# Will this change to a Trainium2 kernel pass its check?

The kernel runs 3 model parts in a row (amd135, samvit, qwen05) on the 8 cores of one Trainium2 chip. It is written with Tile and Bass and kept as a source tree under src/, which a build step joins into one file. The check builds it, runs it in the instruction-level simulator with the race detector on, and compares the outputs with a reference. The source before the change passes.

## The change

~~~diff
--- a/src/amd135/attend.py
+++ b/src/amd135/attend.py
@@ -33,5 +33,5 @@
     softmax.mixed(k, 3 * r + 2, 2, 12 * r + 12)
     for g in range(GROUPS):
         for w in range(WINDOWS):
-            softmax.weights(k, 12 * r + 4 * g + w, columns.width(w))
+            softmax.weights(k, 12 * r + 4 * g + w, 128 - 32 * w, 32 if w == 1 else 0)
 
--- a/src/amd135/columns.py
+++ b/src/amd135/columns.py
@@ -2,7 +2,7 @@
 from src.common import softmax
 from src.common.pe import add
 HALVES = (slice(0, 64), slice(64, 128))
-PARTS = {0: [(0, 128)], 1: [(32, 64), (64, 128)], 2: [(64, 128)], 3: [(96, 128)]}
+FIRST = (0, 0, 64, 96)
 def scores(k, r, g, w):
     t, s, pe = k.t, k.s, k.pe
     m, n = 12 * r + 4 * g + w, 128 - 32 * w
@@ -27,7 +27,8 @@
     last.then_inc(s.st, 1)
 def values(k, r, g, w):
     t, s, pe = k.t, k.s, k.pe
-    m, n = 12 * r + 4 * g + w, 128 - 32 * w
+    m, lo = 12 * r + 4 * g + w, FIRST[w]
+    n = 128 - lo
     pe.wait_ge(s.ex, m + 1)
     if w == 0:
         pe.wait_ge(s.va, r + 1)
@@ -39,13 +40,9 @@
             hl = 2 * hd + a
             v0 = 65 * (4 * g + hl)
             for u in range(2):
-                for lo, hi in PARTS[w]:
-                    at = hd * 2 * n + u * n + lo - 32 * w
-                    lhsT = t.pT[:, m % 3, a, at : at + hi - lo]
-                    first = w == 0 and hl == 0 and u == 0
-                    out = t.bank(3)[lo:hi, 65 * hl : 65 * hl + 65]
-                    last = add(pe, out, lhsT, t.vg[:, 2 * w + u, v0 : v0 + 65], start=first, stop=w == 3 and hl == 3 and u == 1)
+                at = (2 * hd + u) * n
+                out = t.bank(3)[lo:128, 65 * hl : 65 * hl + 65]
+                first, end = w == 0 and hl == 0 and u == 0, w == 3 and hl == 3 and u == 1
+                last = add(pe, out, t.pT[:, m % 4, a, at : at + n], t.vg[:, 2 * w + u, v0 : v0 + 65], start=first, stop=end)
     last.then_inc(s.pvd, 1)
-def width(w):
-    return 4 * (128 - 32 * w)
 
--- a/src/common/arena.py
+++ b/src/common/arena.py
@@ -32,12 +32,12 @@
     ("mE", [2, 6], BF, None),
     ("mL", [6], BF, None),
     ("mT", [3, P], BF, None),
-    ("pT", [3, 2, 512], BF, None),
+    ("pT", [4, 2, 512], BF, None),
     ("rs4", [3, 4], F32, None),
     ("mix", [768], BF, None),
     ("mixT", [6, P], BF, None),
-    ("sg", [2, 512], BF, None),
-    ("hid", [2, 768], BF, None),
+    ("sg", [2, 512], BF, "@pT"),
+    ("hid", [2, 768], BF, "@pT+4096"),
     ("hidT", [24, P], BF, None),
     ("stat", [16], F32, None),
     ("lnst", [16], F32, None),
@@ -78,13 +78,14 @@
     ("yb", [7, 16], BF, "@pT+3904"),
     ("yo", [896], BF, "@pT+4160"),
     ("tabA", [384], F32, "@hidT"),
-    ("tabT", [640], F32, "@ra"),
     ("tabB", [512], F32, "@hidT+1536"),
     ("tq", [1], F32, "@hidT+3584"),
     ("vrow", [P], BF, "@hidT+3648"),
     ("cs2", [2, 32], BF, "@hidT+3904"),
     ("knock", [16], BF, "@hidT+4096"),
     ("knocks", [8, 16], BF, "@hidT+4160"),
+    ("tabT", [640], F32, "@ring+110592"),
+    ("vrow2", [P], BF, "@ring+113152"),
 ]
 BANKS = 8
 class Arena:
--- a/src/common/consts.py
+++ b/src/common/consts.py
@@ -2,11 +2,9 @@
 from concourse import bass
 from src.common.kinds import ALU, BF, CORES, F32, NEG, P
 VECS = [
-    ("amd135_g_a", 0, 0, 6), ("amd135_g_m", 0, 6, 6), ("amd135_g_a", 1, 12, 6), ("amd135_g_m", 1, 18, 6),
-    ("samvit_g_a", None, 24, 6), ("samvit_b_a", None, 30, 6), ("samvit_g_m", None, 36, 6), ("samvit_b_m", None, 42, 6),
-    ("samvit_b_q", None, 48, 6), ("samvit_b_k", None, 54, 6),
-    ("qwen05_g_a", None, 60, 7), ("qwen05_g_m", None, 67, 7), ("qwen05_b_q", None, 74, 7),
-    ("qwen05_b_k", None, 81, 1), ("qwen05_b_v", None, 82, 1),
+    ("samvit_g_a", 24, 6), ("samvit_b_a", 30, 6), ("samvit_g_m", 36, 6), ("samvit_b_m", 42, 6), ("samvit_b_q", 48, 6),
+    ("samvit_b_k", 54, 6), ("qwen05_g_a", 60, 7), ("qwen05_g_m", 67, 7), ("qwen05_b_q", 74, 7), ("qwen05_b_k", 81, 1),
+    ("qwen05_b_v", 82, 1),
 ]
 COS, NVEC = 83, 85
 BROWS = [("samvit_b_v", 0, 1), ("samvit_b_o", 1, 1), ("samvit_b_up", 2, 4), ("samvit_b_down", 6, 1)]
@@ -28,53 +26,66 @@
     return a, b, c, d
 def load(k):
     nc, t, ins = k.nc, k.t, k.ins
-    a, b, c, d = tables(nc)
-    me = nc.sync.partition_id()
+    a, b, c, k.tab_turn = tables(nc)
     x = ins["amd135_x"][:, :].rearrange("(j r i) f -> r j i f", r=CORES, i=16)
-    nc.sync.dma_start(t.xb[:], x[me])
-    me2 = nc.scalar.partition_id()
+    nc.sync.dma_start(t.xb[:], x[nc.sync.partition_id()])
     nc.scalar.dma_start(t.tabA[:], a[:, :])
+    for i, name in enumerate(("amd135_g_a", "amd135_g_m")):
+        nc.scalar.dma_start(t.vrow[12 * i : 12 * i + 12, :], ins[name][:, :].rearrange("l (n p) -> (l n) p", p=P))
+    me = nc.scalar.partition_id()
     for j, name in enumerate(("amd135_cos", "amd135_sin")):
         turn = ins[name][:, :].rearrange("(j r i) f -> r j i f", r=CORES, i=16)
-        nc.scalar.dma_start(t.cs2[:, j], turn[me2])
-    for name, layer, col, n in VECS:
-        src = ins[name][:] if layer is None else ins[name][layer]
-        nc.gpsimd.dma_start(t.vrow[col : col + n, :], src.rearrange("(n p) -> n p", p=P))
-    for i, name in enumerate(("qwen05_cos", "qwen05_sin")):
-        src = bass.AP(tensor=ins[name][:, :].tensor, offset=0, ap=[[32, 1], [0, 4], [1, 32]])
-        nc.gpsimd.dma_start(t.vrow[COS + i : COS + i + 1, :].rearrange("p (n e) -> p n e", n=4), src)
-    nc.scalar.dma_start(t.tabT[:], d[:, :])
+        nc.scalar.dma_start(t.cs2[:, j], turn[me])
+    nc.scalar.dma_start(t.tq[:], c[me])
     nc.scalar.dma_start(t.tabB[:], b[:, :].broadcast_to([P, 512]))
-    nc.scalar.dma_start(t.tq[:], c[me2])
-    nc.gpsimd.memset(t.brow[:], 0.0)
-    for name, row, n in BROWS:
-        nc.gpsimd.dma_start(t.brow[row : row + n, :], ins[name][:].rearrange("(n f) -> n f", f=768))
-    parity = nc.sync.partition_id() % 2
-    bias = ins["samvit_pos_bias"][:, :]
-    for a_half in range(2):
-        src = bass.AP(tensor=bias.tensor, offset=2047 * a_half + 896 - 128 * parity, ap=[[1, P], [4094, 6], [1, 256]])
-        nc.sync.dma_start(t.hank[:, a_half], src)
 def build(k):
     nc, t = k.nc, k.t
     v = nc.vector
+    v.tensor_copy(t.eye[:], t.tabA[:].rearrange("p (n f) -> p n f", n=3))
+    nc.tensor.transpose(t.bank16(7)[:, 0:24], t.vrow[0:24, :], t.eye[0:24, 0, 0:24])
     v.tensor_copy(t.x[:], t.xb[:])
-    v.tensor_copy(t.eye[:], t.tabA[:].rearrange("p (n f) -> p n f", n=3))
+    v.tensor_copy(t.vecs[:, 0:24], t.bank16(7)[:, 0:24])
     v.tensor_copy(t.cs[:, 0:2], t.cs2[:])
     v.tensor_scalar(t.cs[:, 2:4], t.cs2[:], 0.125, None, ALU.mult)
     v.tensor_scalar(t.mask[:], t.tabB[:].rearrange("p (r i) -> p r i", r=8), t.tq[:], NEG, ALU.is_gt, ALU.mult)
     v.tensor_copy(t.maskw[:].rearrange("p u (r i) -> p u r i", r=8), t.mask[:, :, 0:32].rearrange("p r (u i) -> p u r i", u=2))
+    nc.gpsimd.memset(t.stat[:, 15:16], -0.5)
+    nc.gpsimd.memset(t.vA[:], 1.0)
+    nc.gpsimd.memset(t.mT[:], 0.0)
+    nc.gpsimd.memset(t.pT[:, 1], 0.0)
+    nc.gpsimd.memset(t.ones[:], 1.0)
+    nc.gpsimd.memset(t.ones32[:], 1.0)
+    nc.gpsimd.memset(t.brow[:], 0.0)
+def load_later(k):
+    t, s, ins, sp = k.t, k.s, k.ins, k.sp
+    for name, col, n in VECS:
+        sp.dma_start(t.vrow2[col - 24 : col - 24 + n, :], ins[name][:].rearrange("(n p) -> n p", p=P)).then_inc(s.lc, 16)
+    for i, name in enumerate(("qwen05_cos", "qwen05_sin")):
+        src = bass.AP(tensor=ins[name][:, :].tensor, offset=0, ap=[[32, 1], [0, 4], [1, 32]])
+        dst = t.vrow2[COS - 24 + i : COS - 23 + i, :].rearrange("p (n e) -> p n e", n=4)
+        sp.dma_start(dst, src).then_inc(s.lc, 16)
+    sp.dma_start(t.tabT[:], k.tab_turn[:, :]).then_inc(s.lc, 16)
+    for name, row, n in BROWS:
+        sp.dma_start(t.brow[row : row + n, :], ins[name][:].rearrange("(n f) -> n f", f=768)).then_inc(s.lb, 16)
+    parity = sp.partition_id() % 2
+    bias = ins["samvit_pos_bias"][:, :]
+    for a in range(2):
+        src = bass.AP(tensor=bias.tensor, offset=2047 * a + 896 - 128 * parity, ap=[[1, P], [4094, 6], [1, 256]])
+        sp.dma_start(t.hank[:, a], src).then_inc(s.lb, 16)
+def build_later(k):
+    t, s, v = k.t, k.s, k.dve
+    k.pe.wait_ge(s.lc, 16 * (len(VECS) + 3))
+    columns = t.bank16(7)[:, 0 : NVEC - 24]
+    k.pe.wait_ge(s.qt, 1)
+    k.pe.transpose(columns, t.vrow2[0 : NVEC - 24, :], t.eye[0 : NVEC - 24, 0, 0 : NVEC - 24]).then_inc(s.lv2, 1)
+    v.wait_ge(s.lv2, 1)
+    v.tensor_copy(t.vecs[:, 24:NVEC], columns).then_inc(s.lv2, 1)
     v.tensor_copy(t.turn[:], t.tabT[:].rearrange("p (n f) -> p n f", n=5))
     own = t.eye[:, 1, 0:2].unsqueeze(1).broadcast_to([P, 7, 2])
     v.tensor_scalar(t.mnew[:].rearrange("p (g b) -> p g b", b=2), own, -NEG, NEG, ALU.mult, ALU.add)
-    nc.gpsimd.memset(t.ones[:], 1.0)
-    nc.gpsimd.memset(t.ones32[:], 1.0)
-    nc.gpsimd.memset(t.vA[:], 1.0)
-    nc.gpsimd.memset(t.mT[:], 0.0)
-    nc.gpsimd.memset(t.stat[:, 15:16], -0.5)
-    columns = t.bank16(7)[:, 0:NVEC]
-    nc.tensor.transpose(columns, t.vrow[0:NVEC, :], t.eye[0:NVEC, 0, 0:NVEC])
-    v.tensor_copy(t.vecs[:, 0:NVEC], columns)
-    v.tensor_scalar(t.vecs[:, 48:54], t.vecs[:, 48:54], 0.125, None, ALU.mult)
+    v.wait_ge(s.lv2, 2)
+    v.tensor_scalar(t.vecs[:, 48:54], t.vecs[:, 48:54], 0.125, None, ALU.mult).then_inc(s.lv2, 1)
+    k.pe.wait_ge(s.lv2, 2)
 def gain(k, col):
     return lambda c0, c1: k.t.vecs[:, col + c0 : col + c1].unsqueeze(2).broadcast_to([P, c1 - c0, P])
 
--- a/src/common/signals.py
+++ b/src/common/signals.py
@@ -6,6 +6,7 @@
 gu sg hid th hT2 dn
 xa lxa y0a ly0 y1a ly1
 pk lpk pv lpv bn
+lc lb lv2
 kn ck cka ckv hq lhq
 qp qa qd qg pga pgb lpg y2a ly2
 ea ev ep eg es
--- a/src/common/softmax.py
+++ b/src/common/softmax.py
@@ -1,6 +1,7 @@
 from src.common.kinds import ACT, ALU, P, X
 from src.common.pe import add
 RING = 3
+KEPT = 4
 def open_unit(k, n):
     if n >= RING:
         k.pe.wait_ge(k.s.mxf, n - RING + 1)
@@ -13,13 +14,14 @@
     half = slice(64 * a, 64 * a + 64)
     one = k.t.eye[half, 1, r : r + 1].broadcast_to([64, P])
     add(k.pe, out.rearrange("p (u n) -> p u n", u=copies), one, mT[half].unsqueeze(1).broadcast_to([64, copies, n]))
-def weights(k, m, width):
+def weights(k, m, n, at=0):
     t, s = k.t, k.s
     k.act.wait_ge(s.st, m + 1)
-    if m >= RING:
-        k.act.wait_ge(s.pvd, m - RING + 1)
-    src = t.pair(2 + m % 2)[:].rearrange("p (a n) -> p a n", a=2)[:, :, 0:width]
-    k.act.activation(t.pT[:, m % RING, :, 0:width], src, ACT.Exp).then_inc(s.ex, 1)
+    if m >= KEPT:
+        k.act.wait_ge(s.pvd, m - KEPT + 1)
+    src = t.pair(2 + m % 2)[:].rearrange("p (a n) -> p a n", a=2)[:, :, 0 : 4 * n].rearrange("p a (h n) -> p a h n", n=n)
+    out = t.pT[:, m % KEPT, :, 0 : 4 * (n + at)].rearrange("p a (h n) -> p a h n", n=n + at)[:, :, :, at:]
+    k.act.activation(out, src, ACT.Exp).then_inc(s.ex, 1)
 def open_columns(k, m):
     if m >= 2:
         k.pe.wait_ge(k.s.ex, m - 1)
--- a/src/common/stream.py
+++ b/src/common/stream.py
@@ -1,4 +1,7 @@
 from src.common.arena import RING
+def fill_all(k, first, loads, used):
+    for i, pieces in enumerate(loads):
+        fill(k, first + i, pieces, used[i])
 def fill(k, n, pieces, used):
     assert len(pieces) == 2
     if used is not None:
--- a/src/samvit/attend.py
+++ b/src/samvit/attend.py
@@ -65,7 +65,7 @@
             hl = 2 * hd + a
             v0 = 65 * (4 * g + hl)
             for u in range(2):
-                lhsT = t.pT[:, m % 3, a, 256 * hd + 128 * u :][:, 0:128]
+                lhsT = t.pT[:, m % 4, a, 256 * hd + 128 * u :][:, 0:128]
                 out_ = t.bank(3)[:, 65 * hl : 65 * hl + 65]
                 last = add(pe, out_, lhsT, t.vp[:, u, v0 : v0 + 65], start=hl == 0 and u == 0, stop=hl == 3 and u == 1)
     last.then_inc(s.pvd, 1)
@@ -88,5 +88,5 @@
     out.turned(k, ROUND, 0)
     softmax.mixed(k, 3 * ROUND + 2, 2, FIRST_COLUMNS + 3)
     for g in range(3):
-        softmax.weights(k, FIRST_COLUMNS + g, 512)
+        softmax.weights(k, FIRST_COLUMNS + g, 128)
 
--- a/src/samvit/qkv.py
+++ b/src/samvit/qkv.py
@@ -8,6 +8,7 @@
     k.pe.wait_ge(k.s.ld[n % 10], 32 * (n // 10 + 1))
 def products(k):
     t, s, pe = k.t, k.s, k.pe
+    pe.wait_ge(s.lb, 96)
     pe.wait_ge(s.ht, 2 * NORM + 2)
     arrive(k, WK)
     turned(k, 0, WK).then_inc(s.qkv, 1)
--- a/src/schedule.py
+++ b/src/schedule.py
@@ -22,7 +22,7 @@
 from src.samvit import qkv as sam_qkv
 from src.samvit import swap
 AMD135 = """ring kg vg kt eye mask maskw vecs cs csr x xb hT ra rb kr qr kT vA qT mE mL mT pT rs4 mix mixT sg hid hidT stat
-xs"""
+xs brow hank turn mnew tabT vrow2"""
 SAMVIT = "ring eye vecs brow hank x xb hT kT vA qT mE mT pT rs4 mix mixT hid hidT stat lnst xs kp vp kn kpos xq"
 QWEN05 = """ring eye vecs turn ones ones32 mnew stat kpos xq pgh pgx yq qx qa qs qm qh qk qc qg qn vt ma mb mc nm d28 qw qwn rq qo
 ph px sq hq yp ys yb yo"""
@@ -32,22 +32,40 @@
     with k.tc.collective(replica_groups=[list(range(CORES))], shared_outs=[t.knocks[:]], sems=1) as cc:
         inc = cc.remote_dma_broadcast_einops(t.knocks[:], t.knock[:], remote_sem=cc.sems[0], repeat="R p f -> S p R f")
         cc.wait_inc(cc.sems[0], inc, acquire=[t.knocks[:]], block_collective=True)
+def feed(k):
+    s = k.s
+    used = [None] * (RING - 1) + [(s.lv2, 3)] + plan.used(s, 0) + plan.used(s, 1)
+    for r in range(LAYERS):
+        n, loads = LOADS * r, list(plan.loads(k, r))
+        stream.fill_all(k, n, loads[0:3], used[n:])
+        if r == 0:
+            consts.load_later(k)
+        k.sp.wait_ge((s.vr0, s.vr1)[r], 16)
+        stream.fill_all(k, n + 3, loads[3:], used[n + 3 :])
+    n = sam_config.FIRST_LOAD
+    stream.fill_all(k, n, list(sam_plan.loads(k))[0:3], used[n:])
+def feed_more(k):
+    s = k.s
+    used, n = plan.used(s, 1)[2:] + sam_plan.used(s), sam_config.FIRST_LOAD + 3
+    loads = list(sam_plan.loads(k))[3:]
+    k.sp.wait_ge(s.xa, 16)
+    stream.fill_all(k, n, loads[0:3], used)
+    k.sp.wait_ge(s.pv, 16)
+    stream.fill_all(k, n + 3, loads[3:], used[3:])
+    cache.load(k)
+    stream.fill_all(k, q_config.FIRST_LOAD, q_plan.loads(k), used[6:])
 def amd135(k):
     s = k.s
     tensors = k.used(AMD135) + [k.y0_all[:, :, :]]
     with k.tc.tile_critical(done=k.ended(tensors, (s.ep, s.ea, s.ev, s.eg, s.es))):
-        used = [None] * RING
+        feed(k)
         for r in range(LAYERS):
-            for i, pieces in enumerate(plan.loads(k, r)):
-                stream.fill(k, LOADS * r + i, pieces, used[LOADS * r + i])
-            used += plan.used(s, r)
-        for i, pieces in enumerate(sam_plan.loads(k)):
-            stream.fill(k, sam_config.FIRST_LOAD + i, pieces, used[sam_config.FIRST_LOAD + i])
-        for r in range(LAYERS):
-            norm.rms(k, 2 * r, 2 * r, consts.gain(k, 12 * r), EPS)
+            norm.rms(k, 2 * r, 2 * r, consts.gain(k, 6 * r), EPS)
             qkv.products(k, r)
             qkv.turns(k, r)
             qkv.leave(k, r)
+            if r == 0:
+                consts.build_later(k)
             gather.keys_and_values(k, r)
             attend.emit(k, r)
             weight = lambda c, r=r: stream.row(k, *plan.narrow(r, plan.WO + c), 768)
@@ -57,7 +75,7 @@
             out.product(k, r, 1, weight)
             out.residual(k, r)
             gather.release(k, r)
-            norm.rms(k, 2 * r + 1, 2 * r + 1, consts.gain(k, 12 * r + 6), EPS)
+            norm.rms(k, 2 * r + 1, 2 * r + 1, consts.gain(k, 12 + 6 * r), EPS)
             mlp.emit(k, r)
             finish.residual(k, r, r == LAYERS - 1)
         finish.hand_over(k, 2 * LAYERS)
@@ -71,9 +89,7 @@
     s = k.s
     tensors = k.used(SAMVIT) + [k.y1_all[:, :, :]]
     with k.tc.tile_critical(done=k.ended(tensors, (s.ep, s.ea, s.ev, s.eg, s.es))):
-        cache.load(k)
-        for i, pieces in enumerate(q_plan.loads(k)):
-            stream.fill(k, q_config.FIRST_LOAD + i, pieces, ([(s.dn, 2)] + sam_plan.used(s))[i])
+        feed_more(k)
         sam_finish.begin(k)
         norm.layer(k, sam_config.NORM, 0, sam_config.X0, sam_config.G_A, sam_config.B_A, sam_config.EPS)
         sam_qkv.products(k)
@@ -126,8 +142,8 @@
     nc = k.nc
     k.y1_all = nc.dram_tensor("y1_all", [P, CORES, 768], BF)
     k.y0_all = nc.dram_tensor("y0_all", [P, CORES, 768], BF)
+    first_meeting(k)
     consts.load(k)
-    first_meeting(k)
     consts.build(k)
     amd135(k)
     out0 = k.outs[0][:, :].rearrange("(j r i) f -> j i r f", r=CORES, i=16)
~~~

## Review

The change moves tiles in the arena, adds a fourth pT slot and defers loads. Where does arena.py place each tile?

~~~text
$ cat -n src/common/arena.py | sed -n '1,80p'
1	from concourse import mybir
2	from src.common.kinds import BF, F32, P
3	BYTES = {BF: 2, F32: 4}
4	RING, SLOT = 10, 6144
5	ROWS = [
6	    ("ring", [RING, SLOT], BF, None),
7	    ("kg", [8, 768], BF, None),
8	    ("vg", [8, 780], BF, None),
9	    ("kt", [6, 1024], BF, None),
10	    ("eye", [3, P], BF, None),
11	    ("mask", [8, 64], BF, None),
12	    ("maskw", [2, P], BF, None),
13	    ("vecs", [96], F32, None),
14	    ("brow", [768], BF, None),
15	    ("cs", [4, 32], F32, None),
16	    ("csr", [4, 32], F32, None),
17	    ("hank", [2, 6, 256], BF, None),
18	    ("turn", [5, P], BF, None),
19	    ("ones", [P], BF, None),
20	    ("ones32", [P], F32, None),
21	    ("mnew", [14], BF, None),
22	    ("x", [768], F32, None),
23	    ("xb", [768], BF, None),
24	    ("hT", [6, P], BF, None),
25	    ("ra", [768], BF, None),
26	    ("rb", [768], BF, None),
27	    ("kr", [768], BF, None),
28	    ("qr", [768], BF, None),
29	    ("kT", [6, P], BF, None),
30	    ("vA", [12, 65], BF, None),
31	    ("qT", [6, P], BF, None),
32	    ("mE", [2, 6], BF, None),
33	    ("mL", [6], BF, None),
34	    ("mT", [3, P], BF, None),
35	    ("pT", [3, 2, 512], BF, None),
36	    ("rs4", [3, 4], F32, None),
37	    ("mix", [768], BF, None),
38	    ("mixT", [6, P], BF, None),
39	    ("sg", [2, 512], BF, None),
40	    ("hid", [2, 768], BF, None),
41	    ("hidT", [24, P], BF, None),
42	    ("stat", [16], F32, None),
43	    ("lnst", [16], F32, None),
44	    ("xs", [768], BF, "@qr"),
45	    ("kp", [2, 768], BF, "@kt"),
46	    ("vp", [2, 780], BF, "@kt+3072"),
47	    ("kn", [4, 1024], BF, "@kg"),
48	    ("kpos", [4, 8, P], BF, "@vg"),
49	    ("xq", [768], BF, "@kr"),
50	    ("pgh", [8, 14], BF, "@rb"),
51	    ("pgx", [8, 14], F32, "@rb+256"),
52	    ("yq", [8, 112], F32, "@kt"),
53	    ("qx", [7, 2], F32, "@pT"),
54	    ("qa", [7, 2], F32, "@pT+64"),
55	    ("qs", [7, 2], F32, "@pT+128"),
56	    ("qm", [8], F32, "@pT+192"),
57	    ("qh", [7, 2], BF, "@pT+256"),
58	    ("qk", [9, 2], BF, "@pT+320"),
59	    ("qc", [30], F32, "@pT+384"),
60	    ("qg", [14, 2], BF, "@pT+512"),
61	    ("qn", [2], BF, "@pT+576"),
62	    ("vt", [P], BF, "@pT+640"),
63	    ("ma", [28], F32, "@pT+896"),
64	    ("mb", [28], F32, "@pT+1024"),
65	    ("mc", [28], BF, "@pT+1152"),
66	    ("nm", [1], F32, "@pT+1216"),
67	    ("d28", [28], BF, "@pT+1280"),
68	    ("qw", [2, 224], BF, "@pT+1344"),
69	    ("qwn", [2, 14], BF, "@pT+2240"),
70	    ("rq", [28], F32, "@pT+2304"),
71	    ("qo", [7, 2], BF, "@pT+2432"),
72	    ("ph", [7, 2], BF, "@pT+2496"),
73	    ("px", [7, 2], F32, "@pT+2560"),
74	    ("sq", [80], BF, "@pT+2624"),
75	    ("hq", [80], BF, "@pT+2816"),
76	    ("yp", [112], F32, "@pT+3008"),
77	    ("ys", [112], F32, "@pT+3456"),
78	    ("yb", [7, 16], BF, "@pT+3904"),
79	    ("yo", [896], BF, "@pT+4160"),
80	    ("tabA", [384], F32, "@hidT"),
~~~

arena.py lines 5 to 79 show pT with three slots and the qwen tiles lying inside it; lines 53 to 79 end within pT+5952 bytes. How does the rest of arena.py place tiles and handle '@' offsets?

~~~text
$ cat -n src/common/arena.py | sed -n '80,150p'
80	    ("tabA", [384], F32, "@hidT"),
81	    ("tabT", [640], F32, "@ra"),
82	    ("tabB", [512], F32, "@hidT+1536"),
83	    ("tq", [1], F32, "@hidT+3584"),
84	    ("vrow", [P], BF, "@hidT+3648"),
85	    ("cs2", [2, 32], BF, "@hidT+3904"),
86	    ("knock", [16], BF, "@hidT+4096"),
87	    ("knocks", [8, 16], BF, "@hidT+4160"),
88	]
89	BANKS = 8
90	class Arena:
91	    def __init__(self, nc):
92	        size, at = {}, {}
93	        top = 0
94	        for name, shape, kind, place in ROWS:
95	            n = BYTES[kind]
96	            for d in shape:
97	                n *= d
98	            size[name] = n
99	            if place is None:
100	                at[name] = top
101	                top += -(-n // 64) * 64
102	            else:
103	                host, _, more = place[1:].partition("+")
104	                at[name] = at[host] + int(more or 0)
105	        base = -(-nc.sbuf_base // 64) * 64
106	        self.slab = nc.alloc_sbuf_tensor("arena", [P, top + base - nc.sbuf_base], mybir.dt.uint8)
107	        self.names = [row[0] for row in ROWS]
108	        for name, shape, kind, _ in ROWS:
109	            setattr(self, name, nc.alloc_sbuf_tensor_at(name, [P, *shape], kind, offset=base + at[name]))
110	        self.pairs = [nc.alloc_psum_tensor(f"pair{i}", [P, 1024], F32) for i in range(BANKS // 2)]
111	    def bank(self, i):
112	        return self.pairs[i // 2][:, 512 * (i % 2) : 512 * (i % 2) + 512]
113	    def bank16(self, i):
114	        return self.bank(i).bitcast(BF)
115	    def pair(self, i):
116	        return self.pairs[i]
~~~

arena.py lines 92 to 109 place '@' tiles at host plus offset without any size test, so ring+110592 is slot 9 of 12288 bytes. Which lines over the whole source touch the tiles pT, sg and hid, whose bytes the change makes shared?

~~~text
$ grep -rnE 't\.(pT|sg|hid)\b|weights\(|\.used\(s|width' src
src/qwen05/plan.py:8:    load, first, width = {"k": (2, 2688, 128), "v": (3, 0, 128), "gate": (3, 896, 608), "up": (4, 0, 608), "down": (5, 0, 896)}[name]
src/qwen05/plan.py:9:    return FIRST_LOAD + load, first + width * c
src/qwen05/scores.py:50:def weights(k):
src/samvit/mlp.py:36:    flips(k.pe, t.bank16(6 + j % 2), t.hid[:, j % 2], 0, 6, t.eye[:, 0]).then_inc(s.th, 1)
src/samvit/mlp.py:55:        a.activation(t.hid[:, j % 2], t.pair(j % 2)[:, 0:768], ACT.Gelu_apprx_tanh).then_inc(s.hid, 1)
src/samvit/attend.py:68:                lhsT = t.pT[:, m % 3, a, 256 * hd + 128 * u :][:, 0:128]
src/samvit/attend.py:91:        softmax.weights(k, FIRST_COLUMNS + g, 512)
src/schedule.py:43:            used += plan.used(s, r)
src/schedule.py:76:            stream.fill(k, q_config.FIRST_LOAD + i, pieces, ([(s.dn, 2)] + sam_plan.used(s))[i])
src/schedule.py:109:        q_scores.weights(k)
src/common/stream.py:7:        rows, width = src.shape[1], src.shape[2]
src/common/stream.py:8:        dst = k.t.ring[: src.shape[0], n % RING, at : at + rows * width].rearrange("p (r w) -> p r w", r=rows)
src/common/stream.py:12:def row(k, n, at, width):
src/common/stream.py:13:    return k.t.ring[:, n % RING, at : at + width]
src/common/softmax.py:16:def weights(k, m, width):
src/common/softmax.py:21:    src = t.pair(2 + m % 2)[:].rearrange("p (a n) -> p a n", a=2)[:, :, 0:width]
src/common/softmax.py:22:    k.act.activation(t.pT[:, m % RING, :, 0:width], src, ACT.Exp).then_inc(s.ex, 1)
src/amd135/mlp.py:42:    flips(k.pe, t.bank16(6 + j % 2), t.hid[:, j % 2], 0, 4, t.eye[:, 0]).then_inc(s.th, 1)
src/amd135/mlp.py:61:            a.activation(t.sg[:, j % 2], t.bank(2 * (j % 2)), ACT.Silu, scale=t.stat[:, 1:2]).then_inc(s.sg, 1)
src/amd135/mlp.py:74:        v.scalar_tensor_tensor(t.hid[:, j % 2, 0:512], up, t.stat[:, 1:2], t.sg[:, j % 2], ALU.mult, ALU.mult).then_inc(s.hid, 1)
src/amd135/columns.py:44:                    lhsT = t.pT[:, m % 3, a, at : at + hi - lo]
src/amd135/columns.py:49:def width(w):
src/amd135/attend.py:36:            softmax.weights(k, 12 * r + 4 * g + w, columns.width(w))
~~~

The grep listed pT, sg and hid accesses in the two mlp.py, the two attend paths and softmax.py. The next hazard is a load order on the sync queue that may block. How does stream.py wait for a slot and which semaphore does each fill raise?

~~~text
$ cat -n src/common/stream.py | sed -n '1,20p'
1	from src.common.arena import RING
2	def fill(k, n, pieces, used):
3	    assert len(pieces) == 2
4	    if used is not None:
5	        k.sp.wait_ge(*used)
6	    for at, src in pieces:
7	        rows, width = src.shape[1], src.shape[2]
8	        dst = k.t.ring[: src.shape[0], n % RING, at : at + rows * width].rearrange("p (r w) -> p r w", r=rows)
9	        k.sp.dma_start(dst, src).then_inc(k.s.ld[n % RING], 16)
10	def chunks(matrix, first, count):
11	    return matrix.rearrange("(c p) w -> p c w", p=128)[:, first : first + count]
12	def row(k, n, at, width):
13	    return k.t.ring[:, n % RING, at : at + width]
~~~

Stream.fill needs per-load used values. Which loads does amd135/plan.py make, how many per layer, and which semaphores free them?

~~~text
$ cat -n src/amd135/plan.py | sed -n '1,60p'
1	from src.amd135.config import LOADS
2	from src.common.stream import chunks
3	WK, WV, WQ, WO = 0, 6, 12, 18
4	def narrow(r, c):
5	    return LOADS * r + c // 8, 768 * (c % 8)
6	def hidden(r, base, c):
7	    return LOADS * r + base + c // 3, 2048 * (c % 3)
8	def down(r, c):
9	    return LOADS * r + 7 + c // 8, 768 * (c % 8)
10	def loads(k, r):
11	    w = {n: k.ins["amd135_w_" + n][r] for n in ("q", "k", "v", "o", "gate", "up", "down")}
12	    yield (0, chunks(w["k"], 0, 6)), (6 * 768, chunks(w["v"], 0, 2))
13	    yield (0, chunks(w["v"], 2, 4)), (4 * 768, chunks(w["q"], 0, 4))
14	    yield (0, chunks(w["q"], 4, 2)), (2 * 768, chunks(w["o"], 0, 6))
15	    for name in ("gate", "up"):
16	        for c in (0, 3):
17	            yield (0, chunks(w[name], c, 2)), (2 * 2048, chunks(w[name], c + 2, 1))
18	    for c in (0, 8):
19	        yield (0, chunks(w["down"], c, 4)), (4 * 768, chunks(w["down"], c + 4, 4))
20	def used(s, r):
21	    return [(s.qkv, 3 * r + 2), (s.qkv, 3 * r + 3), (s.o, r + 1)] + [(s.gu, 8 * r + 8)] * 4 + [(s.dn, r + 1)] * 2
~~~

Which bank and which semaphores do the amd135 products, turns and leave use, since build_later now writes bank 7 after them?

~~~text
$ cat -n src/amd135/qkv.py | sed -n '1,80p'
1	from src.amd135.plan import WK, WQ, WV, narrow
2	from src.common.kinds import ACT, ALU, P
3	from src.common.pe import flips, wide
4	from src.common.stream import row
5	def products(k, r):
6	    t, s, pe = k.t, k.s, k.pe
7	    ready = -1
8	    for i, first in enumerate((WK, WV, WQ)):
9	        for c in range(6):
10	            if i == 0 and c in (0, 3):
11	                pe.wait_ge(s.ht, 4 * r + (1 if c == 0 else 2))
12	            n, at = narrow(r, first + c)
13	            if n > ready:
14	                pe.wait_ge(s.ld[n % 10], 32 * (n // 10 + 1))
15	                ready = n
16	            last = wide(pe, t.pair(i), t.hT[:, c], row(k, n, at, 768), c == 0, c == 5)
17	        last.then_inc(s.qkv, 1)
18	        if i == 1:
19	            keys_side(k, r, 0)
20	    keys_side(k, r, 1)
21	def keys_side(k, r, which):
22	    t, s = k.t, k.s
23	    k.pe.wait_ge(s.kr, 2 * r + which + 1)
24	    src = (t.kr, t.qr)[which]
25	    flips(k.pe, t.bank16(6 + which), src, 0, 6, t.eye[:, 0]).then_inc(s.tk, 1)
26	def turns(k, r):
27	    t, s, v = k.t, k.s, k.dve
28	    v.wait_ge(s.rs, 2 * r + 1)
29	    v.tensor_scalar(t.csr[:], t.cs[:], t.stat[:, 1:2], None, ALU.mult).then_inc(s.cs, 1)
30	    for which, (bank, out) in enumerate(((0, t.kr), (2, t.qr))):
31	        v.wait_ge(s.qkv, 3 * r + (1, 3)[which])
32	        if which == 0:
33	            v.wait_ge(s.cs, r + 1)
34	        src = t.pair(bank)[:, 0:768].rearrange("p (h t e) -> p h t e", t=2, e=32)
35	        cos = t.csr[:, 2 * which].unsqueeze(1)
36	        sin = t.csr[:, 2 * which + 1].unsqueeze(1).broadcast_to([P, 12, 32])
37	        b = t.rb[:].rearrange("p (h t e) -> p h t e", t=2, e=32)
38	        a = t.ra[:].rearrange("p (h t e) -> p h t e", t=2, e=32)
39	        v.tensor_tensor(a, src, cos.unsqueeze(1).broadcast_to([P, 12, 2, 32]), ALU.mult)
40	        v.scalar_tensor_tensor(b[:, :, 0], src[:, :, 1], -1.0, sin, ALU.mult, ALU.mult)
41	        v.tensor_tensor(b[:, :, 1], src[:, :, 0], sin, ALU.mult).then_inc(s.rp, 1)
42	        v.wait_ge(s.rp, 2 * r + which + 1)
43	        v.tensor_tensor(out[:], t.ra[:], t.rb[:], ALU.add).then_inc(s.kr, 1)
44	def leave(k, r):
45	    t, s, a = k.t, k.s, k.act
46	    a.wait_ge(s.qkv, 3 * r + 2)
47	    a.wait_ge(s.rs, 2 * r + 1)
48	    if r:
49	        a.wait_ge(s.lv, 16 * r)
50	    src = t.pair(1)[:, 0:768].rearrange("p (h e) -> p h e", e=64)
51	    a.activation(t.vA[:, :, 0:64], src, ACT.Copy, scale=t.stat[:, 1:2]).then_inc(s.va, 1)
52	    a.wait_ge(s.tk, 2 * r + 1)
53	    if r:
54	        a.wait_ge(s.lk, 16 * r)
55	    a.copy(t.kT[:].rearrange("p c n -> p (c n)"), t.bank16(6)[:, 0:768]).then_inc(s.kt, 1)
56	    a.wait_ge(s.tk, 2 * r + 2)
57	    a.copy(t.qT[:].rearrange("p c n -> p (c n)"), t.bank16(7)[:, 0:768]).then_inc(s.qt, 1)
~~~

qkv.py lines 46 to 57 show that qt follows the bank 7 copy, and plan.py gives nine loads, with q, k, v and o in loads 0 to 2. Hazards: pT and hid sharing, slot 9, bank 7, lb readers, sync queue blocking, pvd relaxation. What order does columns.py keep?

~~~text
$ cat -n src/amd135/columns.py | sed -n '1,52p'
1	from src.amd135.config import UNITS, first_unit
2	from src.common import softmax
3	from src.common.pe import add
4	HALVES = (slice(0, 64), slice(64, 128))
5	PARTS = {0: [(0, 128)], 1: [(32, 64), (64, 128)], 2: [(64, 128)], 3: [(96, 128)]}
6	def scores(k, r, g, w):
7	    t, s, pe = k.t, k.s, k.pe
8	    m, n = 12 * r + 4 * g + w, 128 - 32 * w
9	    if w == 0:
10	        pe.wait_ge(s.kl, 6 * r + 2 * g + 2)
11	        pe.wait_ge(s.mxf, UNITS * r + first_unit("T", g) + 1)
12	    pair = softmax.open_columns(k, m)
13	    for hd in range(2):
14	        hp, base = 2 * g + hd, 2 * n * hd
15	        for u in range(2):
16	            for a, h in enumerate(HALVES):
17	                out = pair[:, 512 * a + base + u * n :][:, 0:n]
18	                kb = 2 * w + u
19	                add(pe, out, t.kt[h, hp, 128 * kb : 128 * kb + 128], t.qT[h, hp, 32 * w :], start=hd == 0 and u == 0)
20	        for a in range(2):
21	            out = pair[:, 512 * a + base :][:, 0 : 2 * n]
22	            softmax.add_maxima(k, out, a, hd, t.mT[:, g, 32 * w :], n, 2)
23	        for u in range(2):
24	            for a, h in enumerate(HALVES):
25	                out = pair[:, 512 * a + base + u * n :][:, 0:32]
26	                last = add(pe, out, t.maskw[h, u], t.eye[h, 1, 0:32], stop=hd == 1 and u == 1)
27	    last.then_inc(s.st, 1)
28	def values(k, r, g, w):
29	    t, s, pe = k.t, k.s, k.pe
30	    m, n = 12 * r + 4 * g + w, 128 - 32 * w
31	    pe.wait_ge(s.ex, m + 1)
32	    if w == 0:
33	        pe.wait_ge(s.va, r + 1)
34	        pe.wait_ge((s.vr0, s.vr1)[r], 16)
35	        if 3 * r + g:
36	            pe.wait_ge(s.mi, 3 * r + g)
37	    for hd in range(2):
38	        for a in range(2):
39	            hl = 2 * hd + a
40	            v0 = 65 * (4 * g + hl)
41	            for u in range(2):
42	                for lo, hi in PARTS[w]:
43	                    at = hd * 2 * n + u * n + lo - 32 * w
44	                    lhsT = t.pT[:, m % 3, a, at : at + hi - lo]
45	                    first = w == 0 and hl == 0 and u == 0
46	                    out = t.bank(3)[lo:hi, 65 * hl : 65 * hl + 65]
47	                    last = add(pe, out, lhsT, t.vg[:, 2 * w + u, v0 : v0 + 65], start=first, stop=w == 3 and hl == 3 and u == 1)
48	    last.then_inc(s.pvd, 1)
49	def width(w):
50	    return 4 * (128 - 32 * w)
~~~

The columns order is one side of the pvd hazard. Line 48 of columns.py raises pvd, and softmax.py is the next file to read. Which tiles and semaphores do the other functions there guard?

~~~text
$ cat -n src/common/softmax.py | sed -n '1,60p'
1	from src.common.kinds import ACT, ALU, P, X
2	from src.common.pe import add
3	RING = 3
4	def open_unit(k, n):
5	    if n >= RING:
6	        k.pe.wait_ge(k.s.mxf, n - RING + 1)
7	    return k.t.bank(n % RING)
8	def row_maxima(k, n, out, per=1):
9	    k.dve.wait_ge(k.s.mx, n + 1)
10	    src = k.t.bank(n % RING).rearrange("p (h c) -> p h c", h=per)
11	    k.dve.tensor_reduce(out, src, X, ALU.max, negate=True).then_inc(k.s.mxf, 1)
12	def add_maxima(k, out, a, r, mT, n, copies):
13	    half = slice(64 * a, 64 * a + 64)
14	    one = k.t.eye[half, 1, r : r + 1].broadcast_to([64, P])
15	    add(k.pe, out.rearrange("p (u n) -> p u n", u=copies), one, mT[half].unsqueeze(1).broadcast_to([64, copies, n]))
16	def weights(k, m, width):
17	    t, s = k.t, k.s
18	    k.act.wait_ge(s.st, m + 1)
19	    if m >= RING:
20	        k.act.wait_ge(s.pvd, m - RING + 1)
21	    src = t.pair(2 + m % 2)[:].rearrange("p (a n) -> p a n", a=2)[:, :, 0:width]
22	    k.act.activation(t.pT[:, m % RING, :, 0:width], src, ACT.Exp).then_inc(s.ex, 1)
23	def open_columns(k, m):
24	    if m >= 2:
25	        k.pe.wait_ge(k.s.ex, m - 1)
26	    return k.t.pair(2 + m % 2)
27	def mixed(k, gi, g, done):
28	    t, s = k.t, k.s
29	    k.dve.wait_ge(s.pvd, done)
30	    src = t.bank(3)[:, 0:260].rearrange("p (h e) -> p h e", e=65)
31	    k.dve.reciprocal(t.rs4[:, g].unsqueeze(2), src[:, :, 64:65]).then_inc(s.rv, 1)
32	    k.dve.wait_ge(s.rv, gi + 1)
33	    out = t.mix[:, 256 * g : 256 * g + 256].rearrange("p (h e) -> p h e", e=64)
34	    over = t.rs4[:, g].unsqueeze(2).broadcast_to([P, 4, 64])
35	    k.dve.tensor_tensor(out, src[:, :, 0:64], over, ALU.mult).then_inc(s.mi, 1)
~~~

The sync queue waits for xa at the start of samvit. Who sends xa?

~~~text
$ cat -n src/amd135/finish.py | sed -n '1,40p'
1	from src.amd135.config import LAYERS
2	from src.common import exchange, sends
3	from src.common.kinds import ALU
4	def residual(k, r, last):
5	    t, s = k.t, k.s
6	    k.dve.wait_ge(s.dn, r + 1)
7	    k.dve.tensor_tensor(t.xb[:] if last else t.x[:], t.x[:], t.pair(2)[:, 0:768], ALU.add).then_inc(s.x, 1)
8	def hand_over(k, value):
9	    t, s = k.t, k.s
10	    k.pool.wait_ge(s.x, value)
11	    exchange.wait_credits(k, s.crd, LAYERS)
12	    exchange.scatter_rows(k, t.xs[:], t.xb[:], s.xa, s.lxa)
13	    sends.to_rank0(k, lambda r: k.y0_all[:, r], t.xb[:], s.y0a, s.ly0)
~~~

The sync queue then waits for pv before the last three samvit loads. What does samvit/plan.py put into its first six loads?

~~~text
$ cat -n src/samvit/plan.py | sed -n '1,40p'
1	from src.common.stream import chunks
2	from src.samvit.config import FIRST_LOAD
3	WK, WV, WQ, WO = 0, 6, 12, 18
4	def narrow(c):
5	    return FIRST_LOAD + c // 8, 768 * (c % 8)
6	def up(c, j):
7	    return FIRST_LOAD + 3 + c // 2, 3072 * (c % 2) + 768 * j
8	def down(c):
9	    return FIRST_LOAD + 6 + c // 8, 768 * (c % 8)
10	def loads(k):
11	    w = {n: k.ins["samvit_w_" + n] for n in ("q", "k", "v", "o", "up", "down")}
12	    w = {n: a[:, :] for n, a in w.items()}
13	    yield (0, chunks(w["k"], 0, 6)), (6 * 768, chunks(w["v"], 0, 2))
14	    yield (0, chunks(w["v"], 2, 4)), (4 * 768, chunks(w["q"], 0, 4))
15	    yield (0, chunks(w["q"], 4, 2)), (2 * 768, chunks(w["o"], 0, 6))
16	    for c in (0, 2, 4):
17	        yield (0, chunks(w["up"], c, 1)), (3072, chunks(w["up"], c + 1, 1))
18	    for c in (0, 8, 16):
19	        yield (0, chunks(w["down"], c, 4)), (4 * 768, chunks(w["down"], c + 4, 4))
20	def used(s):
21	    return [(s.qkv, 8), (s.qkv, 9), (s.o, 3)] + [(s.gu, 20)] * 3 + [(s.dn, 3)] * 3
~~~

Mlp writes sg and hid, which now lie on pT. Which waits stand before those writes in amd135/mlp.py?

~~~text
$ cat -n src/amd135/mlp.py | sed -n '1,80p'
1	from src.amd135.plan import down, hidden
2	from src.common.kinds import ACT, ALU
3	from src.common.pe import flips, wide
4	from src.common.stream import row
5	BLOCKS = 4
6	def emit(k, r):
7	    gate_up(k, r, 0)
8	    gate_up(k, r, 1)
9	    turn(k, r, 0)
10	    for j in range(BLOCKS):
11	        if j + 2 < BLOCKS:
12	            gate_up(k, r, j + 2)
13	        if j + 1 < BLOCKS and j + 2 >= BLOCKS:
14	            turn(k, r, j + 1)
15	        product(k, r, j)
16	        if j + 2 < BLOCKS:
17	            turn(k, r, j + 1)
18	    act(k, r)
19	    dve(k, r)
20	def gate_up(k, r, j):
21	    t, s, pe = k.t, k.s, k.pe
22	    if j >= 2:
23	        pe.wait_ge(s.hid, 4 * r + j - 1)
24	    elif j == 0:
25	        pe.wait_ge(s.ht, 4 * r + 3)
26	    for side, base in enumerate((3, 5)):
27	        for c in range(6):
28	            n, at = hidden(r, base, c)
29	            if j == 0:
30	                if side == 0 and c == 3:
31	                    pe.wait_ge(s.ht, 4 * r + 4)
32	                if c % 3 == 0:
33	                    pe.wait_ge(s.ld[n % 10], 32 * (n // 10 + 1))
34	            out = t.bank(2 * (j % 2) + side)
35	            last = pe.matmul(out, t.hT[:, c], row(k, n, at + 512 * j, 512), start=c == 0, stop=c == 5)
36	        last.then_inc(s.gu, 1)
37	def turn(k, r, j):
38	    t, s = k.t, k.s
39	    k.pe.wait_ge(s.hid, 4 * r + j + 1)
40	    if j >= 2:
41	        k.pe.wait_ge(s.hT2, 4 * r + j - 1)
42	    flips(k.pe, t.bank16(6 + j % 2), t.hid[:, j % 2], 0, 4, t.eye[:, 0]).then_inc(s.th, 1)
43	def product(k, r, j):
44	    t, s, pe = k.t, k.s, k.pe
45	    pe.wait_ge(s.hT2, 4 * r + j + 1)
46	    for c in range(4 * j, 4 * j + 4):
47	        n, at = down(r, c)
48	        if c % 8 == 0:
49	            pe.wait_ge(s.ld[n % 10], 32 * (n // 10 + 1))
50	        last = wide(pe, t.pair(2), t.hidT[:, c], row(k, n, at, 768), c == 0, c == 15)
51	    if j == BLOCKS - 1:
52	        last.then_inc(s.dn, 1)
53	def act(k, r):
54	    t, s, a = k.t, k.s, k.act
55	    a.wait_ge(s.rs, 2 * r + 2)
56	    for j in range(BLOCKS + 1):
57	        if j < BLOCKS:
58	            a.wait_ge(s.gu, 8 * r + 2 * j + 1)
59	            if 4 * r + j >= 2:
60	                a.wait_ge(s.hid, 4 * r + j - 1)
61	            a.activation(t.sg[:, j % 2], t.bank(2 * (j % 2)), ACT.Silu, scale=t.stat[:, 1:2]).then_inc(s.sg, 1)
62	        if j:
63	            a.wait_ge(s.th, 4 * r + j)
64	            dst = t.hidT[:, 4 * j - 4 : 4 * j].rearrange("p c n -> p (c n)")
65	            a.copy(dst, t.bank16(6 + (j - 1) % 2)[:, 0:512]).then_inc(s.hT2, 1)
66	def dve(k, r):
67	    t, s, v = k.t, k.s, k.dve
68	    for j in range(BLOCKS):
69	        v.wait_ge(s.gu, 8 * r + 2 * j + 2)
70	        v.wait_ge(s.sg, 4 * r + j + 1)
71	        if 4 * r + j >= 2:
72	            v.wait_ge(s.th, 4 * r + j - 1)
73	        up = t.bank(2 * (j % 2) + 1)
74	        v.scalar_tensor_tensor(t.hid[:, j % 2, 0:512], up, t.stat[:, 1:2], t.sg[:, j % 2], ALU.mult, ALU.mult).then_inc(s.hid, 1)
~~~

Only samvit products waits for lb in the change. Which engines in samvit/qkv.py read the bias columns and rows, and which waits stand before them?

~~~text
$ cat -n src/samvit/qkv.py | sed -n '1,60p'
1	from src.common.kinds import ACT, ALU, P
2	from src.common.pe import wide
3	from src.common.stream import row
4	from src.samvit.config import B_K, B_Q8, B_V, NORM
5	from src.samvit.plan import WK, WQ, WV, narrow
6	def arrive(k, c):
7	    n, _ = narrow(c)
8	    k.pe.wait_ge(k.s.ld[n % 10], 32 * (n // 10 + 1))
9	def products(k):
10	    t, s, pe = k.t, k.s, k.pe
11	    pe.wait_ge(s.ht, 2 * NORM + 2)
12	    arrive(k, WK)
13	    turned(k, 0, WK).then_inc(s.qkv, 1)
14	    wide(pe, t.pair(1), bias(k, B_V), t.brow, True, False)
15	    for c in range(6):
16	        if c == 2:
17	            arrive(k, WV + c)
18	        last = wide(pe, t.pair(1), t.hT[:, c], row(k, *narrow(WV + c), 768), False, c == 5)
19	    last.then_inc(s.qkv, 1)
20	    arrive(k, WQ + 4)
21	    turned(k, 2, WQ).then_inc(s.qkv, 1)
22	def bias(k, r):
23	    return k.t.eye[:, 0, r : r + 1].broadcast_to([P, P])
24	def turned(k, pair, first):
25	    t = k.t
26	    for hp in range(6):
27	        out = t.pair(pair)[:, 128 * hp : 128 * hp + 128]
28	        for c in range(6):
29	            n, at = narrow(first + c)
30	            last = k.pe.matmul(out, row(k, n, at + 128 * hp, 128), t.hT[:, c], start=c == 0, stop=c == 5)
31	    return last
32	def leave(k):
33	    t, s = k.t, k.s
34	    over = lambda col: t.vecs[:, col : col + 6].unsqueeze(2).broadcast_to([P, 6, P])
35	    rows = lambda pair: t.pair(pair)[:, 0:768].rearrange("p (c n) -> p c n", c=6)
36	    k.dve.wait_ge(s.qkv, 7)
37	    k.dve.tensor_tensor(t.kT[:], rows(0), over(B_K), ALU.add).then_inc(s.kt, 1)
38	    k.act.wait_ge(s.qkv, 8)
39	    k.act.copy(t.vA[:, :, 0:64], t.pair(1)[:, 0:768].rearrange("p (h e) -> p h e", e=64)).then_inc(s.va, 1)
40	    k.dve.wait_ge(s.qkv, 9)
41	    k.dve.scalar_tensor_tensor(t.qT[:], rows(2), 0.125, over(B_Q8), ALU.mult, ALU.add).then_inc(s.qt, 1)
~~~

samvit/qkv.py line 14 reads brow on PE behind the new lb wait. No line read makes a hazard fire.

## Verdict

1. The change gives pT four slots, puts sg and hid on them, defers tables, and delays loads.
2. Bytes: sg covers pT slot 0, hid starts at slot 2, so the zeros of slot 1 stay. Window 1 has m % 4 = 1 in both layers. PE reads of pT precede the mlp through pvd, mi, the output and norm, and gu (mlp.py lines 53 to 74).
3. weights waits for pvd >= m - 3, the reader of the same slot; open_columns and mi still guard the banks.
4. tabT and vrow2 lie in ring slot 9. Load 9 waits for lv2 = 3, after both reads. lc totals 14 * 16 = 224; the wait asks 224.
5. Bank 7: PE waits for qt (qkv.py line 57), then for lv2 = 2 before later scores.
6. brow: lb totals 6 * 16 = 96, PE waits for 96 before samvit/qkv.py line 14.
7. Sync queue: loads 0 to 2 hold k, v, q and o, enough for vr0 and vr1; loads 3 to 8 follow before the layer's mlp. xa is sent by Pool in finish.py line 12; the k and v products of samvit use loads 0 and 1 (samvit/qkv.py lines 12 to 19), filled earlier. The indices of used match: load 21 takes (o, 2), load 27 takes (dn, 2).
8. Vector columns 24 to 84 fill 61 rows.
9. The sender code of pv and out.py were not read and stay open; they weigh little. The heaviest risk, a blocked sync queue, likely does not occur.

Forecast: passes.

## The check

~~~text
tile_stack_amd135_samvit_qwen05.py: 42 modules, 1544 lines
Relative error of output 0 in the simulator: 5.999e-03
Relative error of output 1 in the simulator: 7.619e-03
Relative error of output 2 in the simulator: 8.393e-03
1 passed
~~~

## What the pass rests on

The verdict run passed, with errors of 5.999e-03, 7.619e-03 and 8.393e-03. tabT and vrow2 lie in ring slot 9, and load 9 waits for lv2 = 3. Is that wait what orders the slot's overwrite after their readers?

The entry (s.lv2, 3) makes the sync queue hold load 9 until PE has transposed vrow2 and DVE has copied tabT, both of which lie in ring slot 9. Without it, load 9 follows the vr0 wait and loads 3 to 8. The gather behind vr0 follows the ACT copies signalled by va and kt, likely not the reads in build_later. The race detector should report a write of load 9 to ring against the PE read of vrow2 or the DVE read of tabT.

~~~diff
--- a/src/schedule.py
+++ b/src/schedule.py
@@ -34,7 +34,7 @@
         cc.wait_inc(cc.sems[0], inc, acquire=[t.knocks[:]], block_collective=True)
 def feed(k):
     s = k.s
-    used = [None] * (RING - 1) + [(s.lv2, 3)] + plan.used(s, 0) + plan.used(s, 1)
+    used = [None] * RING + plan.used(s, 0) + plan.used(s, 1)
     for r in range(LAYERS):
         n, loads = LOADS * r, list(plan.loads(k, r))
         stream.fill_all(k, n, loads[0:3], used[n:])
~~~

Data race: the race detector should raise RaceCondition on ring slot 9, between the sync queue's DMA of load 9 and the read of tabT by DVE or of vrow2 by PE in build_later.

~~~text
tile_stack_amd135_samvit_qwen05.py: 42 modules, 1544 lines
E   concourse.bass_interp.WorkerRaceCondition: Worker process crashed during simulation: 1 (exit code 1), 2 (exit code 1), 3 (exit code 1), 4 (exit code 1), 5 (exit code 1), 6 (exit code 1), 7 (exit code 1), 8 (exit code 1)
E   Worker 1 raised bass_rust.RaceCondition: Single-core race (core 0)
E   WRITE(timed_kernel/ring_94) without proper synchronization with prior op READ(timed_kernel/tabT_175) which is DVE instruction #21, but this WRITE is only synchronized with DVE instructions through #15. The current op is SDMA packets on HWDGE queue of SP (qSPDynamicHW) engines 0,1,2,3,4,5,6,7,8,9,10,11,12,13,14,15 (#39 on engine 0).
E   Prior Instruction I-390 : DVE TensorCopy out=[dt.bfloat16@timed_kernel/turn_106_set:[[640, 128], [1, 640]]] in=[dt.float32@timed_kernel/tabT_175_set:[[640, 128], [1, 640]]]  layer=timed_kernel
E   Current Instruction I-253 :  SP DMACopy out=[dt.bfloat16@timed_kernel/ring_94_set+55296:[[61440, 128], [768, 6], [1, 768]]] in=[dt.bfloat16@amd135_w_k_set+589824:[[768, 128], [98304, 6], [1, 768]]] queue=qSPDynamicHW mode=Copy oob_is_err=True cce_op=AluOpType.bypass single_packet=False ant_dge_precooked=True  update:S[ld9]+=16 layer=timed_kernel
E   Prior READ AP: PhysicalAccessPattern(ap=[[640, 128], [1, 640]], offset=0, dtype=dt.float32, dynamic_ap_info=None, memref='timed_kernel/tabT_175', memsetref='timed_kernel/tabT_175_set', shape_register=None, bass_ap=None)
E   Current WRITE AP: PhysicalAccessPattern(ap=[[61440, 128], [768, 6], [1, 768]], offset=55296, dtype=dt.bfloat16, dynamic_ap_info=None, memref='timed_kernel/ring_94', memsetref='timed_kernel/ring_94_set', shape_register=None, bass_ap=None)
E   Shadow view of prior READ:108
E   Shadow view of current WRITE:795
E   Prior Instruction Traceback:
E     File "test_sim_stack_amd135_samvit_qwen05.py", line 1161, in test_tile_stack_amd135_samvit_qwen05
E       _rtest()
E     File "test_sim_stack_amd135_samvit_qwen05.py", line 867, in test_tile_stack_amd135_samvit_qwen05
E       _ret = tile_stack_amd135_samvit_qwen05_kernel(tc, ins, outs)
E     File "src/main.py:13, in tile_stack_amd135_samvit_qwen05_kernel
E       schedule__run(common_ctx__Ctx(tc, ins, outs))
E     File "src/schedule.py:148, in schedule__run
E       schedule__amd135(k)
E     File "src/schedule.py:68, in schedule__amd135
E       common_consts__build_later(k)
E     File "src/common/consts.py:83, in common_consts__build_later
E       v.tensor_copy(t.turn[:], t.tabT[:].rearrange("p (n f) -> p n f", n=5))
E   Current Instruction Traceback:
E     File "test_sim_stack_amd135_samvit_qwen05.py", line 1161, in test_tile_stack_amd135_samvit_qwen05
E       _rtest()
E     File "test_sim_stack_amd135_samvit_qwen05.py", line 867, in test_tile_stack_amd135_samvit_qwen05
E       _ret = tile_stack_amd135_samvit_qwen05_kernel(tc, ins, outs)
E     File "src/main.py:13, in tile_stack_amd135_samvit_qwen05_kernel
E       schedule__run(common_ctx__Ctx(tc, ins, outs))
E     File "src/schedule.py:148, in schedule__run
E       schedule__amd135(k)
E     File "src/schedule.py:61, in schedule__amd135
E       schedule__feed(k)
E     File "src/schedule.py:40, in schedule__feed
E       common_stream__fill_all(k, n, loads[0:3], used[n:])
E     File "src/common/stream.py:4, in common_stream__fill_all
E       common_stream__fill(k, first + i, pieces, used[i])
E     File "src/common/stream.py:12, in common_stream__fill
E       k.sp.dma_start(dst, src).then_inc(k.s.ld[n % common_arena__RING], 16)
E   caused by RuntimeError: in instruction I-253: OpDebugInfo(OpDebugInfoData { op_name: None, tensorizer_id: None, filename: Some("tile_stack_amd135_samvit_qwen05.py"), lineno: Some(505), bass_funcname: Some("common_stream__fill"), kernel_name: Some("test_tile_stack_amd135_samvit_qwen05:timed_kernel"), 
E   (The other workers' errors are in this exception's `raised`, and on stderr.)
1 failed
~~~

## Why

The change puts tabT and vrow2 in ring slot 9 (arena.py) and, in feed (schedule.py), makes load 9 on the sync queue wait for lv2 = 3. In build_later (consts.py), PE's transpose of vrow2 brings the first increment; the third comes from DVE, after its copy of tabT. With only that wait removed, the detector raised RaceCondition: load 9's write to ring against DVE's read of tabT. This bears out the wait for tabT; the runs do not isolate vrow2, the pT, sg and hid sharing, or the lb and qt waits.

In these runs load 9 held without a wait of its own while tabT lay on ra, outside the ring, and held with tabT in slot 9 behind lv2 = 3, but raced there once that wait was removed.

Read before the verdict: src/common/arena.py:1-80, src/common/arena.py:80-150, src/common/stream.py:1-20, src/amd135/plan.py:1-60, src/amd135/qkv.py:1-80, src/amd135/columns.py:1-52, src/common/softmax.py:1-60, src/amd135/finish.py:1-40, src/samvit/plan.py:1-40, src/amd135/mlp.py:1-80, src/samvit/qkv.py:1-60.
